# Will this change to a Trainium2 kernel pass its check?

The kernel runs 3 model parts in a row (gemma1b, dsv2, olmo1) on the 8 cores of one Trainium2 chip. It is written with Tile and Bass and kept as a source tree under src/, which a build step joins into one file. The check builds it, runs it in the instruction-level simulator with the race detector on, and compares the outputs with a reference. The source before the change passes.

## The change

~~~diff
--- a/src/gemma1b/out.py
+++ b/src/gemma1b/out.py
@@ -75,7 +75,8 @@
 def _send(k, g, scale, ready):
     k.dve.wait(k.m["x1 gained", g], ready)
     a = tt(k.dve, k.sb[f"h_src{g}"][:], norm_room(k, g)[1], over_tiles(scale, KT), ALU.mult)
-    k.m["hT", g] = k.exchange.gather(k.sb[f"hT{g}"][:], k.sb[f"h_src{g}"][:], "R p k t -> S p R k t", after=[a])
+    before = [k.m["hT", 0]] if g == 1 else []
+    k.m["hT", g] = k.exchange.gather(k.sb[f"hT{g}"][:], k.sb[f"h_src{g}"][:], "R p k t -> S p R k t", after=[a, *before])
     return a
 def second_end(k, g, bank):
     scale = k.sb["n_scale"][:, own(g)]
--- a/src/gemma1b/turn_x.py
+++ b/src/gemma1b/turn_x.py
@@ -1,7 +1,6 @@
 import concourse.bass as bass
 from src.common.kit import ACT, ALU, F32
-from src.common.norms import over_tokens
-from src.common.ops import activate, copy, mm, rsqrt, ts, tt, turn
+from src.common.ops import activate, copy, mm, rsqrt, ts, turn
 from src.gemma1b.config import EPS, KT, OWN
 SHARE = (0, 2, 4, 6, 8)
 TURN = (0, 7, 6)
@@ -22,9 +21,10 @@
     k.pe.wait(k.m["x"][2], k.banks.free[bank])
     for kt in tiles_:
         t = turn(k, k.banks.turn(bank, 128, 128, 128 * (kt - 4 * n)), k.sb["x_tok"][:, 2, bass.ds(kt, 128, step=KT)], k.c["ident"], mark=kt == tiles_[-1])
-    k.dve.wait(t)
-    src = k.banks.turn(bank, 128, 128 * len(tiles_)).rearrange("p (k t) -> p k t", k=len(tiles_))
-    e = tt(k.dve, k.sb["xT"][:, 4 * n : tiles_[-1] + 1, 256:384], src, over_tokens(k.g["g_a"][:, 4 * n : tiles_[-1] + 1], 128), ALU.mult)
+    k.act.wait(t, k.m["g_a"])
+    for kt in tiles_:
+        src, gain = k.banks.turn(bank, 128, 128, 128 * (kt - 4 * n)), k.g["g_a"][:, kt : kt + 1]
+        e = activate(k, k.sb["xT"][:, kt, 256:384], src, ACT.Copy, scale=gain)
     k.banks.free[bank] = e
     k.m.setdefault("xT rest", []).append(e)
 def pick(k):
--- a/src/phases/attention.py
+++ b/src/phases/attention.py
@@ -13,9 +13,9 @@
     inputs.load_tables(k)
     act_tables.use(k, "exp")
     consts.fill(k)
-    inputs.load_own(k)
     inputs.pad(k)
     consts.load_gains(k)
+    inputs.load_own(k)
     consts.load_rotation(k)
     d_inputs.load_small(k)
     consts.load_tables(k)
@@ -29,7 +29,7 @@
     inputs.load_x48(k)
     for k0 in (0, 3, 6):
         inputs.load_up(k, "w_up", 0, k0, k0 + 3)
-    inputs.load_up(k, "w_gate", 1, 0, 5)
+    inputs.load_up(k, "w_gate", 1, 0, 9)
 def turn_and_project_keys(k):
     warm(k, 8, 5)
     consts.first_gain(k)
@@ -50,15 +50,16 @@
         qkv.keys(k, kt)
 def first_queries(k):
     turn_x.token_ew(k, 0, 2)
+    turn_x.own_ew(k, 0, 7)
+    warm(k, 4, 2)
     qkv.scales(k, "k", 0)
     qkv.rotate(k, "k", 0, 0)
-    qkv.project(k, "q", 0)
-    turn_x.own_ew(k, 0, 7)
     qkv.scales(k, "k", 1)
     qkv.rotate(k, "k", 1, 1)
+    qkv.project(k, "q", 0)
+    qkv.scales(k, "q", 0)
+    tables.build_queries(k, 1, 0)
     qkv.turn_rotated(k, "k", 0, 0)
-    tables.build_queries(k, 1, 0)
-    qkv.scales(k, "q", 0)
     qkv.turn_rotated(k, "k", 1, 1)
     qkv.rotate(k, "q", 0, 0)
     turn_x.token_squares(k, 2)
@@ -67,51 +68,48 @@
     qkv.project(k, "v", 0)
     qkv.turn_rotated(k, "q", 0, 0)
     qkv.values(k, 0)
+    turn_x.turn_rest(k, 1, 4)
     attend.scores(k, 0, 2)
+    attend.softmax(k, 0, 2)
     qkv.project(k, "v", 1)
-    turn_x.turn_rest(k, 1, 6)
-    turn_x.turn_rest(k, 2, 4)
+    turn_x.turn_rest(k, 2, 6)
     qkv.values(k, 1)
-    attend.softmax(k, 0, 2)
     turn_x.token_ew(k, 2, 3)
     qkv.project(k, "k", 2)
     attend.turn_probs(k, 0, 5)
     qkv.scales(k, "k", 2)
     attend.mix(k, 0, 7)
-    qkv.rotate(k, "k", 2, 1)
+    qkv.project(k, "q", 1)
     out.partial(k, 0, ((0, 0, 3, False), (2, 3, 2, True), (3, 5, 2, False), (5, 7, 2, True)))
 def second_queries(k):
+    qkv.rotate(k, "k", 2, 1)
     turn_x.own_ew(k, 1, 7)
-    qkv.project(k, "q", 1)
     tables.build_queries(k, 1, 1)
-    qkv.turn_rotated(k, "k", 2, 1)
     qkv.scales(k, "q", 1)
     qkv.rotate(k, "q", 1, 0)
+    qkv.project(k, "v", 2)
+    qkv.turn_rotated(k, "k", 2, 1)
+    qkv.values(k, 2)
     consts.turn_gains(k, 5)
-    turn_x.own_x(k, 0)
-    qkv.project(k, "v", 2)
-    qkv.turn_rotated(k, "q", 1, 0)
-    attend.scores(k, 1, 3)
-    qkv.values(k, 2)
-    attend.softmax(k, 1, 3)
+    turn_x.own_x(k, 2)
 def residual(k):
     out.over_heads(k, 0, 0)
-    out.first_norm(k, 0, 6)
+    out.first_norm(k, 0, 3)
     out.second_start(k, 0)
-    attend.turn_probs(k, 1, 4)
+    qkv.turn_rotated(k, "q", 1, 0)
     out.second_squares(k, 0)
     out.second_start(k, 1)
     out.second_end(k, 0, 7)
-    attend.mix(k, 1, 5)
     out.second_squares(k, 1)
-    out.second_end(k, 1, 6)
-    out.partial(k, 1, ((2, 0, 5, False), (3, 5, 4, True)))
+    attend.scores(k, 1, 3)
+    out.second_end(k, 1, 5)
+    attend.softmax(k, 1, 3)
 def gemma1b_attention(k):
     first_loads(k)
     turn_and_project_keys(k)
     first_queries(k)
-    inputs.load_up(k, "w_gate", 1, 5, 9, k.m["w parts", 0].ready)
-    inputs.load_up(k, "w_up", 1, 0, 9)
+    inputs.load_up(k, "w_up", 1, 0, 9, k.m["w parts", 0].ready)
+    d_inputs.load_kv(k)
     second_queries(k)
     residual(k)
     act_tables.use(k, "gelu")
--- a/src/phases/mlp.py
+++ b/src/phases/mlp.py
@@ -1,13 +1,12 @@
 from src.common import act_tables
 from src.dsv2 import fold
 from src.dsv2 import inputs as d_inputs
-from src.gemma1b import finish, inputs, mlp, out
+from src.gemma1b import attend, finish, inputs, mlp, out
 UP = ((0, 2), (1, 3))
 def stream_for_dsv2(k):
-    d_inputs.load_kv(k, [k.m["hT", 0], k.m["kr", "q", 1], k.m["xo"]])
-    inputs.load_down(k, 0, 3)
+    inputs.load_down(k, 0, 3, k.m["hT", 1].ready)
     inputs.load_down(k, 3, 7)
-    d_inputs.load_tiles(k, "w_q", 0, 16)
+    d_inputs.load_tiles(k, "w_q", 0, 16, [k.m["head scale", "q", 1], k.m["xo"]])
     d_inputs.load_tiles(k, "w_lift", 0, 4)
     d_inputs.load_tiles(k, "w_o", 0, 16)
 def gemma1b_down(k, g, banks=(0, 1, 2)):
@@ -15,11 +14,13 @@
         mlp.down_part(k, g, c, banks[c], c == 1)
 def last_group(k, n):
     return {
-        1: [lambda: fold.turn_tables(k, 7)],
-        4: [lambda: out.late_residual(k, 0, 4, 5)],
-        6: [lambda: out.late_residual(k, 1, 4, 5)],
-        7: [lambda: out.late_residual(k, 2, 4, 5)],
-        8: [lambda: out.late_residual(k, 3, 4, 5)],
+        0: [lambda: attend.turn_probs(k, 1, 4), lambda: attend.mix(k, 1, 5)],
+        1: [lambda: out.partial(k, 1, ((6, 0, 5, False), (7, 5, 4, True)))],
+        3: [lambda: fold.turn_tables(k, 7)],
+        9: [lambda: out.late_residual(k, 0, 4, 5)],
+        11: [lambda: out.late_residual(k, 1, 4, 5)],
+        12: [lambda: out.late_residual(k, 2, 4, 5)],
+        13: [lambda: out.late_residual(k, 3, 4, 5)],
     }.get(n, [])
 def gemma1b_mlp(k):
     up = lambda g, j: mlp.up_tile(k, g, j, UP[j % 2])
@@ -28,7 +29,7 @@
         up(g, j)
         for step in last_group(k, n):
             step()
-        for i in {7: (0,), 8: (1, 2), 9: (3, 4), 10: (5,), 11: (6,), 12: (7,), 13: (8,)}.get(n, ()):
+        for i in {2: (0,), 3: (1,), 4: (2, 3), 5: (4, 5), 6: (6,), 7: (7,), 8: (8,)}.get(n, ()):
             fold.fold_tile(k, "wkv", i)
     act_tables.use(k, "exp")
     d_inputs.pad(k, [k.m["x1", 2], k.m["y_attn", 1]])
~~~

## Review

The diff reorders src/phases/attention.py and changes PSUM bank numbers in several calls, such as turn_x.turn_rest, turn_x.own_x and out.first_norm. The first question is which order of steps first_queries in src/phases/attention.py holds before the change, so that the moved calls can be placed against their neighbours.

~~~text
$ cat -n src/phases/attention.py | sed -n '1,80p'
1	from src.common import act_tables, consts
2	from src.common.warm import warm
3	from src.dsv2 import inputs as d_inputs
4	from src.gemma1b import attend, inputs, out, qkv, tables, turn_x
5	def first_loads(k):
6	    k.read_core_index()
7	    consts.load_ident(k)
8	    inputs.load_x(k, 0)
9	    consts.load_gain(k)
10	    inputs.load_x(k, 1)
11	    inputs.load_head_gains(k)
12	    inputs.load_keys(k)
13	    inputs.load_tables(k)
14	    act_tables.use(k, "exp")
15	    consts.fill(k)
16	    inputs.load_own(k)
17	    inputs.pad(k)
18	    consts.load_gains(k)
19	    consts.load_rotation(k)
20	    d_inputs.load_small(k)
21	    consts.load_tables(k)
22	    k.exchange.prime()
23	    inputs.load_qkv(k, "w_q", k.m["x"][1])
24	    inputs.load_qkv(k, "w_v")
25	    inputs.load_last_x(k)
26	    inputs.load_out(k)
27	    for k0 in (0, 3, 6):
28	        inputs.load_up(k, "w_gate", 0, k0, k0 + 3)
29	    inputs.load_x48(k)
30	    for k0 in (0, 3, 6):
31	        inputs.load_up(k, "w_up", 0, k0, k0 + 3)
32	    inputs.load_up(k, "w_gate", 1, 0, 5)
33	def turn_and_project_keys(k):
34	    warm(k, 8, 5)
35	    consts.first_gain(k)
36	    turn_x.pick(k)
37	    turn_x.token_squares(k, 0)
38	    for kt in range(9):
39	        turn_x.turn_tile(k, kt)
40	        if kt > 2:
41	            qkv.keys(k, kt - 3)
42	        if kt == 2:
43	            turn_x.token_squares(k, 1)
44	            warm(k, 4, 5)
45	        if kt == 4:
46	            tables.spread_gains(k, 1)
47	        if kt > 4:
48	            tables.build_keys(k, 1, kt - 5)
49	    for kt in range(6, 9):
50	        qkv.keys(k, kt)
51	def first_queries(k):
52	    turn_x.token_ew(k, 0, 2)
53	    qkv.scales(k, "k", 0)
54	    qkv.rotate(k, "k", 0, 0)
55	    qkv.project(k, "q", 0)
56	    turn_x.own_ew(k, 0, 7)
57	    qkv.scales(k, "k", 1)
58	    qkv.rotate(k, "k", 1, 1)
59	    qkv.turn_rotated(k, "k", 0, 0)
60	    tables.build_queries(k, 1, 0)
61	    qkv.scales(k, "q", 0)
62	    qkv.turn_rotated(k, "k", 1, 1)
63	    qkv.rotate(k, "q", 0, 0)
64	    turn_x.token_squares(k, 2)
65	    turn_x.token_scales(k, 0, 3)
66	    turn_x.turn_rest(k, 0, 6)
67	    qkv.project(k, "v", 0)
68	    qkv.turn_rotated(k, "q", 0, 0)
69	    qkv.values(k, 0)
70	    attend.scores(k, 0, 2)
71	    qkv.project(k, "v", 1)
72	    turn_x.turn_rest(k, 1, 6)
73	    turn_x.turn_rest(k, 2, 4)
74	    qkv.values(k, 1)
75	    attend.softmax(k, 0, 2)
76	    turn_x.token_ew(k, 2, 3)
77	    qkv.project(k, "k", 2)
78	    attend.turn_probs(k, 0, 5)
79	    qkv.scales(k, "k", 2)
80	    attend.mix(k, 0, 7)
~~~

Lines 51 to 80 give the old order: project q 0 at line 55 came before own_ew at line 56 and before rotate k 1 at line 58; the change moves project q 0 behind both and project q 1 into first_queries. The question is which banks and waits qkv.project, scales, rotate and turn_rotated use.

~~~text
$ cat -n src/gemma1b/qkv.py | sed -n '1,80p'
1	import concourse.bass as bass
2	from src.common.kit import ACT, ALU, F32
3	from src.common.ops import activate, copy, mm, rsqrt, stt, tt, turn
4	from src.gemma1b.config import KT
5	BANK = {("k", 0): 2, ("k", 1): 3, ("k", 2): 4, ("q", 0): 5, ("q", 1): 6, ("v", 0): 7, ("v", 1): 0, ("v", 2): 1}
6	def _mm(k, what, i, kt):
7	    w, n = k.sb[f"w_{what}"][:, kt, :], _rows(what, i)
8	    if what == "q":
9	        x = k.sb["xT"][:, kt, bass.ds(k.pe_parity + 256 * i, n, step=2)]
10	    else:
11	        x = k.sb["xT"][:, kt, 128 * i : 128 * i + 128]
12	    return mm(k, k.banks.acc(BANK[what, i], n, 256), x, w, kt == 0, kt == KT - 1, mark=kt == KT - 1)
13	def keys(k, kt):
14	    k.pe.wait(k.m["xT"][kt], k.m["w_k"], [k.banks.free[BANK["k", i]] for i in range(2)])
15	    for i in range(2):
16	        k.m["proj", "k", i] = _mm(k, "k", i, kt)
17	def project(k, what, i):
18	    late = i == 2 or (what, i) == ("q", 1)
19	    k.pe.wait(k.m["xT rest" if late else "xT"], k.m[f"w_{what}"], k.banks.free[BANK[what, i]])
20	    for kt in range(KT):
21	        k.m["proj", what, i] = _mm(k, what, i, kt)
22	def values(k, i):
23	    bank = BANK["v", i]
24	    k.act.wait(k.m["proj", "v", i], k.m["r", i])
25	    e = activate(k, k.sb["v"][:, i, :], k.banks.acc(bank, 128, 256), ACT.Copy, scale=k.sb["x_r"][:, i : i + 1])
26	    k.banks.free[bank] = e
27	    k.m.setdefault("v", []).append(e)
28	def _rows(what, i):
29	    return 64 if (what, i) == ("q", 1) else 128
30	def _scale(k, what, i):
31	    n, at = _rows(what, i), i + 3 * (what == "q")
32	    return k.sb["h_ssq"][0:n, at : at + 1], k.sb["h_rr"][0:n, at : at + 1]
33	def scales(k, what, i):
34	    sb, n = k.sb, _rows(what, i)
35	    if "h_ssq" not in sb.tensors:
36	        sb.tiny("h_ssq", [128, 5], F32), sb.tiny("h_rr", [128, 5], F32)
37	    src, (ssq, rr) = k.banks.acc(BANK[what, i], n, 256), _scale(k, what, i)
38	    k.act.wait(k.m["proj", what, i], k.m.get("junk"))
39	    a = k.m["junk"] = activate(k, sb["junk"][0:n, 0, 0:256], src, ACT.Square, accum=ssq)
40	    ew, ew_ready = (sb["x_ew"], k.m["ew", i]) if what == "k" else (sb["q_ew"], k.m["q ew", i])
41	    k.act.wait(a, ew_ready)
42	    k.m["head scale", what, i] = rsqrt(k, rr, rr, ssq, 1.0 / 256, ew[0:n, i : i + 1])
43	def rotate(k, what, i, slot):
44	    sb, dve, pool, n = k.sb, k.dve, k.pool, _rows(what, i)
45	    src, (_, rr) = k.banks.acc(BANK[what, i], n, 256), _scale(k, what, i)
46	    dve.wait(k.m["head scale", what, i], k.m["table", what] if what == "k" else k.m["table", what, i], k.m.get(("t free", slot)))
47	    c, s = "c" + what, "s" + what
48	    t1, t2, kr = sb["t1"][0:n, slot, :], sb["t2"][0:n, slot, :], sb["kr"][0:n, slot, :]
49	    stt(dve, t1, src, rr, sb[c][0:n, i, :], ALU.mult, ALU.mult)
50	    a = stt(dve, t2, src, rr, sb[s][0:n, i, :], ALU.mult, ALU.mult)
51	    k.banks.free[BANK[what, i]] = a
52	    pool.wait(a, k.m.get(("kr free", slot)))
53	    tt(pool, kr[:, 0:128], t1[:, 0:128], t2[:, 128:256], ALU.subtract)
54	    k.m["t free", slot] = k.m["kr", what, i] = tt(pool, kr[:, 128:256], t1[:, 128:256], t2[:, 0:128], ALU.add)
55	def turn_rotated(k, what, i, slot):
56	    sb, n, bank = k.sb, _rows(what, i), BANK[what, i]
57	    k.pe.wait(k.m["kr", what, i], k.banks.free[bank])
58	    for half in (0, 1):
59	        t = turn(k, k.banks.turn(bank, 128, n, n * half), sb["kr"][0:n, slot, 128 * half : 128 * half + 128], k.c["ident"][0:n, 0:n], mark=half == 1)
60	    k.m["kr free", slot] = t
61	    k.dve.wait(t)
62	    e = copy(k.dve, sb[f"{what}T"][:, :, 128 * i : 128 * i + n], k.banks.turn(bank, 128, 2 * n).rearrange("p (h t) -> p h t", h=2))
63	    k.banks.free[bank] = e
64	    k.m.setdefault(f"{what}T", []).append(e)
~~~

qkv.py line 5 puts projection k 0 in bank 2, filled by keys at lines 13 to 16 and read by scales at line 39 and rotate at lines 49 and 50. The diff puts warm(k, 4, 2) between those fills and reads. The question is what src/common/warm.py, imported at line 2 of attention.py, does with the arguments 4 and 2, and which waits it takes.

~~~text
$ cat -n src/common/warm.py | sed -n '1,30p'
1	from src.common.ops import mm
2	def warm(k, n, bank):
3	    k.pe.wait(k.m["ones"], k.banks.free[bank])
4	    ones = k.sb["ones"][:]
5	    for _ in range(n):
6	        t = mm(k, k.banks.acc(bank, 128, 512), ones, ones.unsqueeze(1).to_broadcast([128, 4, 128]), True, True, mark=_ == n - 1)
7	    k.banks.free[bank] = t
~~~

warm.py lines 3 to 7 write all 512 columns of bank 2 with start set, after a wait on ones and banks.free[2]; rotate k 0 sets the latter only later, at qkv.py line 51. Open hazards: bank 2 clobbered or raced, new load waits that may block, and tiles placed by load order. The question is where banks.acc, free, wait and mark are defined.

~~~text
$ grep -rnE '^class |def (acc|wait|mm|turn|activate|tt|gather|load_kv|load_tiles|load_down|load_up|token_ew|own_ew|prime|use|tiny|own_x|queue|done)\(|free = |tile_pool|race|def ready|ready =|skip_' src
src/gemma1b/inputs.py:38:def load_up(k, name, part, k0, k1, after=()):
src/gemma1b/inputs.py:42:def load_down(k, k0, k1, after=()):
src/gemma1b/turn_x.py:38:def token_ew(k, i0, i1):
src/gemma1b/turn_x.py:55:def own_ew(k, i, bank):
src/gemma1b/turn_x.py:65:def own_x(k, bank):
src/gemma1b/finish.py:8:    y, ready = total(k, g, bank)
src/gemma1b/finish.py:23:    ready = [k.m["y0 sq", g], k.m["twos"]]
src/gemma1b/qkv.py:40:    ew, ew_ready = (sb["x_ew"], k.m["ew", i]) if what == "k" else (sb["q_ew"], k.m["q ew", i])
src/common/finished.py:1:class Finished:
src/common/finished.py:13:    def done(self):
src/common/act_tables.py:2:def use(k, name):
src/common/kit.py:14:class Kit:
src/common/arena.py:5:class Arena:
src/common/arena.py:20:    def tiny(self, name, shape, dtype):
src/common/banks.py:2:class Banks:
src/common/banks.py:6:        self.free = [None] * 8
src/common/banks.py:7:    def acc(self, b, n, cols, first=0):
src/common/banks.py:9:    def turn(self, b, n, cols, first=0):
src/common/stream.py:4:class Stream:
src/common/lanes.py:1:class Mark:
src/common/lanes.py:4:class Lane:
src/common/lanes.py:9:    def done(self, inst):
src/common/lanes.py:14:    def wait(self, *marks):
src/common/consts.py:24:class Batch:
src/common/ops.py:2:def mm(k, out, lhsT, rhs, start, stop, mark=False):
src/common/ops.py:5:def turn(k, out, in_, ident, mark=False):
src/common/ops.py:8:def activate(k, out, in_, func, scale=1.0, bias=None, accum=None):
src/common/ops.py:13:def tt(lane, out, a, b, op):
src/common/exchange.py:4:class Exchange:
src/common/exchange.py:16:        mark.ready = after
src/common/exchange.py:19:    def prime(self):
src/common/exchange.py:25:    def gather(self, out, in_, word, after=()):
src/dsv2/inputs.py:11:def load_kv(k, after=()):
src/dsv2/inputs.py:15:def load_tiles(k, name, k0, k1, after=()):
src/dsv2/inputs.py:18:def load_up(k, name, k0, k1, after):
src/dsv2/inputs.py:29:def load_down(k, hidden, after):
src/build.py:43:class Module:
~~~

The grep places Lane.wait and done in src/common/lanes.py, Banks in src/common/banks.py, and shows load_kv with a default for after; exchange.py line 16 sets a ready field on a mark. The question is whether a wait in lanes.py is an explicit engine wait on a semaphore count.

~~~text
$ cat -n src/common/lanes.py | sed -n '1,60p'
1	class Mark:
2	    def __init__(self, sem, value):
3	        self.sem, self.value = sem, value
4	class Lane:
5	    def __init__(self, tc, eng, name):
6	        self.eng, self.name = eng, name
7	        self.sem = tc.alloc_semaphore(f"lane_{name}")
8	        self.count, self.seen = 0, {}
9	    def done(self, inst):
10	        inst.then_inc(self.sem, 1)
11	        self.count += 1
12	        self.last = Mark(self.sem, self.count)
13	        return self.last
14	    def wait(self, *marks):
15	        want = {}
16	        for m in flat(marks):
17	            if m.value > max(want.get(id(m.sem), (0,))[0], self.seen.get(id(m.sem), 0)):
18	                want[id(m.sem)] = (m.value, m.sem)
19	        for key, (value, sem) in want.items():
20	            self.eng.wait_ge(sem, value)
21	            self.seen[key] = value
22	def flat(marks):
23	    for m in marks:
24	        if m is None:
25	            continue
26	        if isinstance(m, (list, tuple)):
27	            yield from flat(m)
28	        else:
29	            yield m
~~~

The same grep places Banks at src/common/banks.py line 2 with free set to None for 8 banks at line 6. The question is whether banks.acc and banks.turn return fixed views of one PSUM tensor per bank number, so that bank 2 of warm and bank 2 of projection k 0 are the same memory, and who allocates it.

~~~text
$ cat -n src/common/banks.py | sed -n '1,30p'
1	from concourse import mybir
2	class Banks:
3	    def __init__(self, nc):
4	        self.f32 = [nc.alloc_psum_tensor(f"bank{b}", [128, 512], mybir.dt.float32) for b in range(8)]
5	        self.bf16 = [t.bitcast(mybir.dt.bfloat16) for t in self.f32]
6	        self.free = [None] * 8
7	    def acc(self, b, n, cols, first=0):
8	        return self.f32[b][0:n, first : first + cols]
9	    def turn(self, b, n, cols, first=0):
10	        return self.bf16[b][0:n, first : first + cols]
~~~

lanes.py lines 15 to 21 issue an explicit wait_ge per semaphore, for the highest requested mark not yet seen, and banks.py lines 4 and 8 give fixed raw tensors, so warm and projection k 0 share bank 2 from column 0. The question is whether own_ew, which the diff puts just before warm, or token_ew gives the Activation engine a later mark of the tensor engine before scales k 0 reads.

~~~text
$ cat -n src/gemma1b/turn_x.py | sed -n '8,80p'
8	def turn_tile(k, kt):
9	    b = TURN[kt % 3]
10	    k.pe.wait(k.m["ident"], k.banks.free[b])
11	    for i in range(2):
12	        k.pe.wait(k.m["x"][i])
13	        t = turn(k, k.banks.turn(b, 128, 128, 128 * i), k.sb["x_tok"][:, i, bass.ds(kt, 128, step=KT)], k.c["ident"], mark=i == 1)
14	    out, src, gain = k.sb["xT"][:, kt, 0:256], k.banks.turn(b, 128, 256), k.g["g_a"][:, kt : kt + 1]
15	    lane = k.dve if kt in SHARE else k.act
16	    lane.wait(t, k.m["g_a"])
17	    e = ts(k.dve, out, src, gain, ALU.mult) if kt in SHARE else activate(k, out, src, ACT.Copy, scale=gain)
18	    k.banks.free[b] = e
19	    k.m.setdefault("xT", []).append(e)
20	def turn_rest(k, n, bank):
21	    tiles_ = range(4 * n, min(4 * n + 4, KT))
22	    k.pe.wait(k.m["x"][2], k.banks.free[bank])
23	    for kt in tiles_:
24	        t = turn(k, k.banks.turn(bank, 128, 128, 128 * (kt - 4 * n)), k.sb["x_tok"][:, 2, bass.ds(kt, 128, step=KT)], k.c["ident"], mark=kt == tiles_[-1])
25	    k.dve.wait(t)
26	    src = k.banks.turn(bank, 128, 128 * len(tiles_)).rearrange("p (k t) -> p k t", k=len(tiles_))
27	    e = tt(k.dve, k.sb["xT"][:, 4 * n : tiles_[-1] + 1, 256:384], src, over_tokens(k.g["g_a"][:, 4 * n : tiles_[-1] + 1], 128), ALU.mult)
28	    k.banks.free[bank] = e
29	    k.m.setdefault("xT rest", []).append(e)
30	def pick(k):
31	    k.m["pick"] = copy(k.dve, k.sb.tiny("pick", [128, 64], F32)[:], k.c["ident"][:, bass.ds(k.dve_pid % 2, 64, step=2)])
32	def token_squares(k, i):
33	    sb = k.sb
34	    if i == 0:
35	        sb.tiny("x_ssq", [128, 3], F32)
36	    k.act.wait(k.m["x"][i])
37	    k.m["x_ssq", i] = activate(k, sb["junk"][:, i, :], sb["x_tok"][:, i, :], ACT.Square, accum=sb["x_ssq"][:, i : i + 1])
38	def token_ew(k, i0, i1):
39	    sb, c = k.sb, slice(i0, i1)
40	    if i0 == 0:
41	        for n in ("x_w", "x_r", "x_ew"):
42	            sb.tiny(n, [128, 3], F32)
43	    k.dve.wait([k.m["x_ssq", i] for i in range(i0, i1)])
44	    a = ts(k.dve, sb["x_w"][:, c], sb["x_ssq"][:, c], 1.0 / 1152, ALU.mult, EPS, ALU.add)
45	    k.dve.wait(a)
46	    b = ts(k.dve, sb["x_ew"][:, c], sb["x_w"][:, c], EPS, ALU.mult)
47	    for i in range(i0, i1):
48	        k.m["ew", i] = b
49	def token_scales(k, i0, i1):
50	    sb, r = k.sb, k.sb["x_r"][:, i0:i1]
51	    k.act.wait([k.m["x_ssq", i] for i in range(i0, i1)], k.m["eps"])
52	    e = rsqrt(k, r, r, sb["x_ssq"][:, i0:i1], 1.0 / 1152, sb["eps"][:])
53	    for i in range(i0, i1):
54	        k.m["r", i] = e
55	def own_ew(k, i, bank):
56	    sb, n = k.sb, 64 * (2 - i)
57	    if i == 0:
58	        sb.tiny("q_ew", [128, 2], F32)
59	    out = k.banks.acc(bank, n, 1)
60	    for part, j in enumerate((0, 1) if i == 0 else (2,)):
61	        k.pe.wait(k.m["ew", j], k.m["pick"], k.banks.free[bank])
62	        t = mm(k, out[64 * part : 64 * part + 64, :], sb["pick"][:], sb["x_ew"][:, j : j + 1], True, True, mark=True)
63	    k.dve.wait(t)
64	    k.m["q ew", i] = k.banks.free[bank] = copy(k.dve, sb["q_ew"][0:n, i : i + 1], out)
65	def own_x(k, bank):
66	    k.pe.wait(k.m["x48"], k.banks.free[bank])
67	    for kt in range(KT):
68	        t = turn(k, k.banks.turn(bank, 128, OWN, OWN * kt), k.sb["x48"][:, 128 * kt : 128 * kt + 128], k.c["ident"][0:48, 0:48], mark=kt == KT - 1)
69	    k.dve.wait(t)
70	    k.m["xo"] = k.banks.free[bank] = copy(k.dve, k.sb["xo"][:], k.banks.turn(bank, 128, 432).rearrange("p (k t) -> p k t", k=KT))
~~~

turn_x.py lines 63 to 64 and 43 to 48 put the results of own_ew and token_ew on the vector engine, and the matmul of own_ew precedes warm, so those lines give Activation no mark later than warm. Slot order is another hazard, since the diff moves load_kv without its waits and gives waits to the first load_down and to the load_tiles of w_q. The question is what Stream in src/common/stream.py, found by the earlier grep, allocates and waits for.

~~~text
$ cat -n src/common/stream.py | sed -n '1,60p'
1	from src.common.lanes import Mark
2	def tiles(dram, k0, k1, p=128):
3	    return dram[p * k0 : p * k1, :].rearrange("(k p) c -> p k c", p=p)
4	class Stream:
5	    def __init__(self, k, depth=16):
6	        self.k, self.depth, self.count = k, depth, 0
7	        self.ring = [k.tc.alloc_semaphore(f"stream{i}") for i in range(depth)]
8	    def load(self, out, in_, after=()):
9	        sp = self.k.sp
10	        sp.wait(after)
11	        turn, slot = divmod(self.count, self.depth)
12	        self.count += 1
13	        if turn:
14	            sp.wait(Mark(self.ring[slot], 16 * turn))
15	        sp.eng.dma_start(out=out, in_=in_).then_inc(self.ring[slot], 16)
16	        return Mark(self.ring[slot], 16 * (turn + 1))
~~~

stream.py lines 9 to 15 show an explicit DMA queue order: the loads wait for after and for the ring slot 16 loads earlier. It names no memory tiles. The question is where load_up and load_down in src/gemma1b/inputs.py, named in the diff, write, since the diff now loads w_gate part 1 tiles 5 to 8 early without w parts.

~~~text
$ cat -n src/gemma1b/inputs.py | sed -n '1,60p'
1	import numpy as np
2	import concourse.bass as bass
3	from src.common.consts import NEVER, Batch, inline
4	from src.common.stream import tiles
5	from src.gemma1b.config import FF, GROUPS, HIDDEN, KT, PAD, PARTS, WINDOW
6	def masks():
7	    out = []
8	    for p in (0, 1):
9	        gap = np.arange(p, 384, 2)[:, None] - np.arange(384)[None, :]
10	        out.append(np.where((gap >= 0) & (gap < WINDOW), 0.0, NEVER))
11	    return np.stack(out, axis=1)
12	def load_x(k, *tiles_):
13	    x = k.ins["gemma1b_x"].rearrange("(i p) d -> p i d", p=128)
14	    for i in tiles_:
15	        batch = Batch(k, k.act, f"x{i}")
16	        batch.load(k.sb["x_tok"][:, i, :], x[:, i, :])
17	        k.m.setdefault("x", []).append(batch.mark())
18	def load_last_x(k):
19	    k.m["x"].append(k.stream.load(k.sb["x_tok"][:, 2, :], k.ins["gemma1b_x"][256:384, :]))
20	def _by_row(k, name):
21	    return k.sb[name][:], k.ins[f"gemma1b_{name}"].rearrange("(p k) c -> p k c", k=KT)
22	def load_keys(k):
23	    batch = Batch(k, k.act, "w_k")
24	    batch.load(*_by_row(k, "w_k"))
25	    k.m["w_k"] = batch.mark()
26	def load_qkv(k, name, after=()):
27	    k.m[name] = k.stream.load(*_by_row(k, name), after)
28	def load_tables(k):
29	    batch = Batch(k, k.act, "cos")
30	    for name in ("cos", "sin"):
31	        batch.load(k.sb[name][:], k.ins[f"gemma1b_{name}"].rearrange("(i p) d -> p i d", p=128))
32	    k.m["cos"] = batch.mark()
33	def load_x48(k):
34	    x, x48 = k.ins["gemma1b_x"], k.sb["x48"]
35	    k.m["x48"] = [k.stream.load(x48[16 * g : 16 * g + 16, :], x[bass.ds(k.sp_pid * 16 + 128 * g, 16), :]) for g in range(GROUPS)]
36	def load_out(k):
37	    k.m["w_o"] = k.stream.load(k.sb["w_o"][:], tiles(k.ins["gemma1b_w_o"], 0, 2))
38	def load_up(k, name, part, k0, k1, after=()):
39	    c0, c1 = PARTS[part]
40	    out = k.sb[name][:, FF * k0 : FF * k1].rearrange("p (k c) -> p k c", c=FF)[:, :, c0:c1]
41	    k.m.setdefault((name, part), []).append(k.stream.load(out, tiles(k.ins[f"gemma1b_{name}"], k0, k1)[:, :, c0:c1], after))
42	def load_down(k, k0, k1, after=()):
43	    down, n, full = k.ins["gemma1b_w_down"], HIDDEN[-1][1], min(k1, 6)
44	    if k0 < full:
45	        k.m.setdefault("w_down", []).append(k.stream.load(k.sb["w_down"][:, k0:full, :], tiles(down, k0, full), after))
46	    if k1 == 7:
47	        k.m.setdefault("w_down", []).append(k.stream.load(k.sb["w_down"][0:n, 6, :], down[768:864, :], after))
48	def pad(k):
49	    for name in ("w_gate", "w_up"):
50	        k.m["pad"] = k.pool.done(k.nc.gpsimd.memset(k.sb[name][:, KT * FF : KT * FF + PAD], 0.0))
51	def load_head_gains(k):
52	    batch = Batch(k, k.act, "gemma_gains")
53	    for i, name in enumerate(("g_kn", "g_qn")):
54	        batch.load(k.sb["head_gains"][0:1, 256 * i : 256 * i + 256], k.ins[f"gemma1b_{name}"].rearrange("(a c) -> a c", a=1))
55	    k.m["g_n"] = batch.mark()
56	def load_own(k):
57	    sb, c = k.sb, Batch(k, k.pool, "gemma_own")
58	    own, mask = bass.ds(k.pool_pid % 2, 1), inline(k, "gemma_mask", masks())
59	    for name in ("cos", "sin"):
60	        src, t = k.ins[f"gemma1b_{name}"].rearrange("(i two) d -> i two d", two=2), sb[f"{name}_q"]
~~~

inputs.py lines 38 to 47 store into named tensors w_gate, w_up and w_down, and do not say where these lie or who shares their bytes. The question is where w_gate, w_up and w_down are placed, and which marks the w parts wait in the diff stands for.

~~~text
$ grep -rnE 'w_gate|w parts|"w_down|wkv|"x_tok"|"w_v"|"head scale"|"kr", "q"|place|\.free\[2\]' src
src/olmo1/plan.py:2:def place(k):
src/main.py:10:        "gemma1b_w_q": (None, HEADS), "gemma1b_w_o": (HEADS, None), "gemma1b_w_gate": (None, ALL), "gemma1b_w_up": (None, ALL), "gemma1b_w_down": (ALL, None),
src/main.py:12:        "dsv2_w_gate": (None, ALL), "dsv2_w_up": (None, ALL), "dsv2_w_down": (ALL, None),
src/main.py:19:    gemma_plan.place(k)
src/main.py:20:    dsv2_plan.place(k)
src/main.py:21:    olmo1_plan.place(k)
src/gemma1b/inputs.py:16:        batch.load(k.sb["x_tok"][:, i, :], x[:, i, :])
src/gemma1b/inputs.py:19:    k.m["x"].append(k.stream.load(k.sb["x_tok"][:, 2, :], k.ins["gemma1b_x"][256:384, :]))
src/gemma1b/inputs.py:45:        k.m.setdefault("w_down", []).append(k.stream.load(k.sb["w_down"][:, k0:full, :], tiles(down, k0, full), after))
src/gemma1b/inputs.py:47:        k.m.setdefault("w_down", []).append(k.stream.load(k.sb["w_down"][0:n, 6, :], down[768:864, :], after))
src/gemma1b/inputs.py:49:    for name in ("w_gate", "w_up"):
src/gemma1b/mlp.py:6:    for w, bank in zip(("w_gate", "w_up"), banks):
src/gemma1b/mlp.py:11:        if w == "w_gate":
src/gemma1b/mlp.py:19:    for w, bank, out in (("w_gate", banks[0], sb["gate2"]), ("w_up", banks[1], sb[f"hid{g}"])):
src/gemma1b/mlp.py:42:    pe.wait(k.m["w_down"], k.banks.free[bank])
src/gemma1b/mlp.py:46:            t = mm(k, k.banks.acc(bank, 128, 128, 128 * (m - 3 * c)), sb["w_down"][0:size, j, 128 * m : 128 * m + 128], sb[f"hid{g}"][0:size, j, :],
src/gemma1b/turn_x.py:13:        t = turn(k, k.banks.turn(b, 128, 128, 128 * i), k.sb["x_tok"][:, i, bass.ds(kt, 128, step=KT)], k.c["ident"], mark=i == 1)
src/gemma1b/turn_x.py:24:        t = turn(k, k.banks.turn(bank, 128, 128, 128 * (kt - 4 * n)), k.sb["x_tok"][:, 2, bass.ds(kt, 128, step=KT)], k.c["ident"], mark=kt == tiles_[-1])
src/gemma1b/turn_x.py:37:    k.m["x_ssq", i] = activate(k, sb["junk"][:, i, :], sb["x_tok"][:, i, :], ACT.Square, accum=sb["x_ssq"][:, i : i + 1])
src/gemma1b/plan.py:4:def place(k):
src/gemma1b/plan.py:6:    row("A", 0, ("x_tok", [128, 3, 1152], BF), ("xT", [128, 9, 384], BF), ("w_k", [128, 9, 256], BF), ("w_v", [128, 9, 256], BF),
src/gemma1b/plan.py:9:    row("B", 0, ("w_gate", [128, KT * FF + PAD], BF), ("w_up", [128, KT * FF + PAD], BF), ("w_down", [128, 7, 1152], BF))
src/gemma1b/qkv.py:42:    k.m["head scale", what, i] = rsqrt(k, rr, rr, ssq, 1.0 / 256, ew[0:n, i : i + 1])
src/gemma1b/qkv.py:46:    dve.wait(k.m["head scale", what, i], k.m["table", what] if what == "k" else k.m["table", what, i], k.m.get(("t free", slot)))
src/gemma1b/out.py:6:def partial(k, a, places):
src/gemma1b/out.py:10:    for bank, m0, count, on_act in places:
src/gemma1b/out.py:23:    k.m["w parts", a] = k.exchange.scatter(flat("w_dst"), flat("w_src"), "R p S f -> S p R f", after=parts)
src/gemma1b/out.py:25:    k.pe.wait(k.m["w parts", a], k.banks.free[bank])
src/phases/mlp.py:7:    d_inputs.load_kv(k, [k.m["hT", 0], k.m["kr", "q", 1], k.m["xo"]])
src/phases/mlp.py:32:            fold.fold_tile(k, "wkv", i)
src/phases/attention.py:24:    inputs.load_qkv(k, "w_v")
src/phases/attention.py:28:        inputs.load_up(k, "w_gate", 0, k0, k0 + 3)
src/phases/attention.py:32:    inputs.load_up(k, "w_gate", 1, 0, 5)
src/phases/attention.py:113:    inputs.load_up(k, "w_gate", 1, 5, 9, k.m["w parts", 0].ready)
src/dsv2/inputs.py:12:    kv, raw = tiles(k.ins["dsv2_w_kv"], 0, 16), k.sb["d_wkv_raw"]
src/dsv2/inputs.py:13:    k.m["d_wkv_raw"] = [k.stream.load(raw[:, :, 0:128], kv[:, :, bass.ds((k.sp_pid // 2) * 128, 128)], after),
src/dsv2/project.py:11:    k.pe.wait(k.m["yr", g], k.m["d_wkv"], k.banks.free[bank])
src/dsv2/project.py:13:        mm(k, out[:, 0:64], sb["d_wkv"][:, kt, 0:128], y[:, bass.ds(k.pe_parity * 4, 4), kt, :], kt == 0, kt == YT - 1)
src/dsv2/project.py:15:        t = mm(k, out[:, 64:192], sb["d_wkv"][:, kt, 64:192], y[:, :, kt, :], kt == 0, kt == YT - 1, mark=kt == YT - 1)
src/dsv2/plan.py:3:def place(k):
(52 lines in all)
~~~

gemma1b/plan.py line 9 puts w_gate, w_up and w_down in row B side by side, and out.py line 23 makes w parts the mark of the scatter in partial. dsv2/inputs.py line 13 loads d_wkv_raw, whose wait on hT, kr and xo the diff drops. The question is where d_wkv_raw lies in the placement rows and which tiles share those bytes.

~~~text
$ grep -rnE '\("[a-zA-Z_0-9]+", \[[0-9A-Za-z_]+,|row\(' src
src/olmo1/project.py:6:    temp = sb.tiny("o_rot_t", [128, 128], F32)
src/olmo1/project.py:10:    k.m["o_rot"] = stt(dve, sb.tiny("o_rot", [128, 128], BF)[:], k.c["swap128"], k.g["sin"], temp[:], ALU.mult, ALU.add)
src/olmo1/project.py:12:    k.m["ones_f"] = k.pool.done(k.nc.gpsimd.memset(sb.tiny("ones_f", [128, 1], F32)[:], 1.0))
src/olmo1/project.py:31:    scale = sb.tiny("o_scale", [128, 48], F32)
src/olmo1/plan.py:4:    row("B", 0, ("o_kT", [128, 96, 128], BF), ("o_w", [128, 16, 768], BF))
src/olmo1/plan.py:5:    row("C", 0, ("o_keys", [128, 4, 16, 128], BF))
src/olmo1/plan.py:6:    at = row("C", 0, ("o_v0", [128, 64, 128], BF), ("y1T", [128, 8, 2, 48], BF), ("o_c", [128, 16, 48], BF), ("o_sq", [128, 16, 48], BF),
src/olmo1/plan.py:7:             ("o_mix", [128, 8, 2, 48], BF))
src/olmo1/plan.py:9:    row("D", 36864, ("o_v1", [128, 16, 128], BF))
src/olmo1/plan.py:10:    at = row("D", 46272, ("o_v2", [128, 16, 128], BF), ("o_wo", [128, 16, 256], BF))
src/olmo1/plan.py:12:    at = row("D", 40960, ("o_e", [96, 128], F32), ("o_p", [96, 128], BF), ("o_pT", [128, 96], BF), ("o_qk", [128, 4, 48], BF),
src/olmo1/plan.py:13:             ("o_vT", [128, 96], F32), ("o_q", [128, 96], BF), ("o_qxk", [128, 96], F32))
src/olmo1/plan.py:15:    row("D", 25600, ("o_cg", [128, 16, 48], BF))
src/olmo1/plan.py:16:    row("D", 31232, ("o_s", [128, 96], F32))
src/olmo1/out.py:9:    y2 = sb.tiny("y2b", [128, 2, 48], BF)
src/olmo1/out.py:13:    tok = k.sb.tiny("y2_tok", [48, 256], BF)
src/gemma1b/inputs.py:20:def _by_row(k, name):
src/gemma1b/inputs.py:24:    batch.load(*_by_row(k, "w_k"))
src/gemma1b/inputs.py:27:    k.m[name] = k.stream.load(*_by_row(k, name), after)
src/gemma1b/turn_x.py:31:    k.m["pick"] = copy(k.dve, k.sb.tiny("pick", [128, 64], F32)[:], k.c["ident"][:, bass.ds(k.dve_pid % 2, 64, step=2)])
src/gemma1b/turn_x.py:35:        sb.tiny("x_ssq", [128, 3], F32)
src/gemma1b/turn_x.py:58:        sb.tiny("q_ew", [128, 2], F32)
src/gemma1b/plan.py:6:    row("A", 0, ("x_tok", [128, 3, 1152], BF), ("xT", [128, 9, 384], BF), ("w_k", [128, 9, 256], BF), ("w_v", [128, 9, 256], BF),
src/gemma1b/plan.py:7:        ("w_q", [128, 9, 256], BF), ("w_o", [128, 2, 1152], BF),
src/gemma1b/plan.py:9:    row("B", 0, ("w_gate", [128, KT * FF + PAD], BF), ("w_up", [128, KT * FF + PAD], BF), ("w_down", [128, 7, 1152], BF))
src/gemma1b/plan.py:10:    row("C", 22656, ("junk", [128, 3, 1152], BF), ("x48", [48, 1152], BF))
src/gemma1b/plan.py:11:    at = row("D", 0, ("mask", [128, 2, 384], BF), ("cos", [128, 3, 128], BF), ("sin", [128, 3, 128], BF), ("head_gains", [1, 512], BF),
src/gemma1b/plan.py:12:             ("ck", [128, 3, 256], F32), ("sk", [128, 3, 256], F32), ("cq", [128, 2, 256], F32), ("sq", [128, 2, 256], F32),
src/gemma1b/plan.py:13:             ("kT", [128, 2, 384], BF), ("qT", [128, 2, 192], BF), ("v", [128, 3, 256], BF), ("t1", [128, 2, 256], F32),
src/gemma1b/plan.py:14:             ("t2", [128, 2, 256], F32), ("kr", [128, 2, 256], BF), ("prob", [128, 2, 384], F32), ("probn", [128, 2, 384], BF),
src/gemma1b/plan.py:15:             ("probT", [128, 3, 192], BF))
src/gemma1b/plan.py:16:    at = row("D", at, ("mixT", [128, 2, 192], BF), ("cos_q", [128, 2, 128], BF), ("sin_q", [128, 2, 128], BF))
src/gemma1b/plan.py:18:    at = row("D", 32768, ("xo", [128, KT, OWN], BF), ("x1", [128, KT, OWN], F32), ("nsq", [128, KT, OWN], BF), ("yg", [128, KT, OWN], F32))
src/gemma1b/plan.py:20:        at = row("D", at, (f"h_src{g}", [128, KT, EACH], BF), (f"yr_src{g}", [128, KT + 2, EACH], BF))
src/gemma1b/plan.py:21:    at = row("D", at, ("y0_tok", [16, 1152], BF))
src/gemma1b/plan.py:24:        row("D", BLOCK * g + 4096, (f"y_src{g}", [128, 8, KT, EACH], BF), (f"y_dst{g}", [128, 8, KT, EACH], BF))
src/gemma1b/plan.py:25:    row("D", BLOCK * 2, ("hT2", [128, 8, KT, EACH], BF), ("hid2", [128, 7, 128], BF), ("gate2", [128, 7, 128], BF))
src/gemma1b/plan.py:26:    at = row("D", 43712, *((f"hT{g}", [128, 8, KT, EACH], BF) for g in (0, 1)), *((f"hid{g}", [128, 7, 128], BF) for g in (0, 1)),
src/gemma1b/plan.py:27:             ("act1", [128, 2, 128], BF))
src/gemma1b/qkv.py:36:        sb.tiny("h_ssq", [128, 5], F32), sb.tiny("h_rr", [128, 5], F32)
(72 lines in all)
~~~

Those rows put x48 in row C and kr in row D but do not show d_wkv_raw (40 of 72 lines printed), so the load_kv overlap stays open. The hazard in bank 2 weighs more. Since nothing read orders the matmuls of warm with the Square of scales, the question is whether lib/ shows a detector rule for unordered PSUM accesses.

~~~text
$ grep -rnE '[Rr]ace.?(detect|condition|check)|detect_race|happens.before|vector.?clock' lib/concourse
(library or docs, not printed)
~~~

The listing printed no rule for PSUM. The placement of d_wkv_raw and the deadlock hazard stay open. The remaining question is whether the check reports the unordered accesses to bank 2.

## Verdict

1. The change puts warm(k, 4, 2) in first_queries between the keys projections and scales k 0.
2. Projection k 0 lives in bank 2 (qkv.py line 5). keys fills it; scales reads it on Activation (line 39), and rotate reads it on the vector engine (lines 49 and 50), setting banks.free[2] only at line 51.
3. Before, the printed first_queries put no tensor-engine write of bank 2 between keys and those reads. Now warm (warm.py lines 3 to 7) waits for ones and the old banks.free[2], then writes all 512 columns of the same raw tensor (banks.py lines 4 and 8), over columns 0 to 255 of the live projection.
4. The wait of scales at line 38 takes proj k 0, a mark made before warm. The ew mark comes from the vector engine (turn_x.py lines 43 to 48). own_ew precedes warm and hands its result to the vector engine. lanes.py line 20 waits for requested marks alone. Nothing read orders Square against warm; the data is destroyed too, but the detector likely raises first.
5. kr slots: the new order keeps turn_rotated k 1 before rotate k 2 in slot 1, and line 52 waits for kr free: closed.
6. Open: load_kv without its waits, since the placement of d_wkv_raw was not seen (it could be a second race); moved attend and out steps, and the gather order, for deadlock. Both weigh less than step 4.

Forecast: data race.

## The check

~~~text
tile_stack_gemma1b_dsv2_olmo1.py: 47 modules, 1829 lines
E   concourse.bass_interp.WorkerRaceCondition: Worker process crashed during simulation: 1 (exit code 1), 2 (exit code 1), 3 (exit code 1), 4 (exit code 1), 5 (exit code 1), 6 (exit code 1), 7 (exit code 1), 8 (exit code 1)
E   Worker 1 raised bass_rust.PsumBankConflict: PSUM bank conflict (core 0): PE WRITE(bank2) and the earlier Activation READ(bank2) both use PSUM bank 2, partitions 0-31, and nothing orders them: the earlier instruction is Activation instruction #16 and engine PE is only synchronized with Activation instructions through #15. Two engines may not access one 2048-byte PSUM bank within the same 32-partition quadrant at the same time, reads included and whether or not their bytes overlap (here partitions 0-127 on Activation and 0-127 on PE): the bank is one single-ported RAM per partition and the hardware does not arbitrate. On trn2 the NEFF runs to completion and NRT reports TRAINIUM_NC_ERROR_TYPE_PSUM_COLLISION (NRT_EXEC_COMPLETED_WITH_ERR, code 1004), a colliding read can return corrupted data and a colliding Activation or DVE write is mostly dropped; measured for every pairing of a PE write, an Activation read or write and a DVE read or write in one block, clean across quadrants and across banks. Order the two with a semaphore wait, or put them on different banks. (neuron-cc's schedul
E   Prior Instruction I-437 : ACT Activation wait:S[lane_pe]>=13 out=[dt.bfloat16@timed_kernel/junk_107_set:[[3456, 128], [1, 256]], dt.float32@timed_kernel/h_ssq_434_set:[[5, 128], [1, 1]]] in=[dt.float32@bank2_set:[[512, 128], [1, 256]], 0, 1, 0] func=ActivationFunctionType.Square  update:S[lane_act]++1 layer=timed_kernel
E   Current Instruction I-430 :  PE Matmult out=[dt.float32@bank2_set:[[512, 128], [1, 512]]] in=[dt.bfloat16@timed_kernel/ones_255_set:[[128, 128], [0, 4], [1, 128]], dt.bfloat16@timed_kernel/ones_255_set:[[128, 128], [1, 128]]] start_tensor_calc=True stop_tensor_calc=True tile_size=(128, 128) tile_position=(0, 0)  layer=timed_kernel
E   Prior READ AP: PhysicalAccessPattern(ap=[[512, 128], [1, 256]], offset=0, dtype=dt.float32, dynamic_ap_info=None, memref='bank2', memsetref='bank2_set', shape_register=None, bass_ap=None)
E   Current WRITE AP: PhysicalAccessPattern(ap=[[512, 128], [1, 512]], offset=0, dtype=dt.float32, dynamic_ap_info=None, memref='bank2', memsetref='bank2_set', shape_register=None, bass_ap=None)
E   Prior Instruction Traceback:
E     File "test_sim_stack_gemma1b_dsv2_olmo1.py", line 1161, in test_tile_stack_gemma1b_dsv2_olmo1
E       _rtest()
E     File "test_sim_stack_gemma1b_dsv2_olmo1.py", line 867, in test_tile_stack_gemma1b_dsv2_olmo1
E       _ret = tile_stack_gemma1b_dsv2_olmo1_kernel(tc, ins, outs)
E     File "src/main.py:26, in tile_stack_gemma1b_dsv2_olmo1_kernel
E       schedule__run(k)
E     File "src/schedule.py:3, in schedule__run
E       phases_attention__gemma1b_attention(k)
E     File "src/phases/attention.py:110, in phases_attention__gemma1b_attention
E       phases_attention__first_queries(k)
E     File "src/phases/attention.py:55, in phases_attention__first_queries
E       gemma1b_qkv__scales(k, "k", 0)
E     File "src/gemma1b/qkv.py:39, in gemma1b_qkv__scales
E       a = k.m["junk"] = common_ops__activate(k, sb["junk"][0:n, 0, 0:256], src, common_kit__ACT.Square, accum=ssq)
E     File "src/common/ops.py:10, in common_ops__activate
E       return k.act.done(k.nc.scalar.activation(out, in_, func, scale=scale, accum_out=accum, **kw))
E   Current Instruction Traceback:
E     File "test_sim_stack_gemma1b_dsv2_olmo1.py", line 1161, in test_tile_stack_gemma1b_dsv2_olmo1
E       _rtest()
E     File "test_sim_stack_gemma1b_dsv2_olmo1.py", line 867, in test_tile_stack_gemma1b_dsv2_olmo1
E       _ret = tile_stack_gemma1b_dsv2_olmo1_kernel(tc, ins, outs)
E     File "src/main.py:26, in tile_stack_gemma1b_dsv2_olmo1_kernel
E       schedule__run(k)
E     File "src/schedule.py:3, in schedule__run
E       phases_attention__gemma1b_attention(k)
E     File "src/phases/attention.py:110, in phases_attention__gemma1b_attention
E       phases_attention__first_queries(k)
E     File "src/phases/attention.py:54, in phases_attention__first_queries
E       common_warm__warm(k, 4, 2)
E     File "src/common/warm.py:6, in common_warm__warm
E       t = common_ops__mm(k, k.banks.acc(bank, 128, 512), ones, ones.unsqueeze(1).to_broadcast([128, 4, 128]), True, True, mark=_ == n - 1)
E     File "src/common/ops.py:3, in common_ops__mm
E       inst = k.nc.tensor.matmul(out, lhsT=lhsT, rhs=rhs, start=start, stop=stop)
E   (The other workers' errors are in this exception's `raised`, and on stderr.)
1 failed
~~~

## Finding the cause

The check names a PsumBankConflict in bank 2: Matmult I-430 of warm (attention.py line 54) against Square I-437 of scales k 0 (qkv.py line 39), with no order between them. The question is whether another bank is idle at line 54: which calls of the changed first_queries and of turn_and_project_keys name bank 5, used by the two older warm calls.

~~~text
$ cat -n src/phases/attention.py | sed -n '33,112p'
33	def turn_and_project_keys(k):
34	    warm(k, 8, 5)
35	    consts.first_gain(k)
36	    turn_x.pick(k)
37	    turn_x.token_squares(k, 0)
38	    for kt in range(9):
39	        turn_x.turn_tile(k, kt)
40	        if kt > 2:
41	            qkv.keys(k, kt - 3)
42	        if kt == 2:
43	            turn_x.token_squares(k, 1)
44	            warm(k, 4, 5)
45	        if kt == 4:
46	            tables.spread_gains(k, 1)
47	        if kt > 4:
48	            tables.build_keys(k, 1, kt - 5)
49	    for kt in range(6, 9):
50	        qkv.keys(k, kt)
51	def first_queries(k):
52	    turn_x.token_ew(k, 0, 2)
53	    turn_x.own_ew(k, 0, 7)
54	    warm(k, 4, 2)
55	    qkv.scales(k, "k", 0)
56	    qkv.rotate(k, "k", 0, 0)
57	    qkv.scales(k, "k", 1)
58	    qkv.rotate(k, "k", 1, 1)
59	    qkv.project(k, "q", 0)
60	    qkv.scales(k, "q", 0)
61	    tables.build_queries(k, 1, 0)
62	    qkv.turn_rotated(k, "k", 0, 0)
63	    qkv.turn_rotated(k, "k", 1, 1)
64	    qkv.rotate(k, "q", 0, 0)
65	    turn_x.token_squares(k, 2)
66	    turn_x.token_scales(k, 0, 3)
67	    turn_x.turn_rest(k, 0, 6)
68	    qkv.project(k, "v", 0)
69	    qkv.turn_rotated(k, "q", 0, 0)
70	    qkv.values(k, 0)
71	    turn_x.turn_rest(k, 1, 4)
72	    attend.scores(k, 0, 2)
73	    attend.softmax(k, 0, 2)
74	    qkv.project(k, "v", 1)
75	    turn_x.turn_rest(k, 2, 6)
76	    qkv.values(k, 1)
77	    turn_x.token_ew(k, 2, 3)
78	    qkv.project(k, "k", 2)
79	    attend.turn_probs(k, 0, 5)
80	    qkv.scales(k, "k", 2)
81	    attend.mix(k, 0, 7)
82	    qkv.project(k, "q", 1)
83	    out.partial(k, 0, ((0, 0, 3, False), (2, 3, 2, True), (3, 5, 2, False), (5, 7, 2, True)))
84	def second_queries(k):
85	    qkv.rotate(k, "k", 2, 1)
86	    turn_x.own_ew(k, 1, 7)
87	    tables.build_queries(k, 1, 1)
88	    qkv.scales(k, "q", 1)
89	    qkv.rotate(k, "q", 1, 0)
90	    qkv.project(k, "v", 2)
91	    qkv.turn_rotated(k, "k", 2, 1)
92	    qkv.values(k, 2)
93	    consts.turn_gains(k, 5)
94	    turn_x.own_x(k, 2)
95	def residual(k):
96	    out.over_heads(k, 0, 0)
97	    out.first_norm(k, 0, 3)
98	    out.second_start(k, 0)
99	    qkv.turn_rotated(k, "q", 1, 0)
100	    out.second_squares(k, 0)
101	    out.second_start(k, 1)
102	    out.second_end(k, 0, 7)
103	    out.second_squares(k, 1)
104	    attend.scores(k, 1, 3)
105	    out.second_end(k, 1, 5)
106	    attend.softmax(k, 1, 3)
107	def gemma1b_attention(k):
108	    first_loads(k)
109	    turn_and_project_keys(k)
110	    first_queries(k)
111	    inputs.load_up(k, "w_up", 1, 0, 9, k.m["w parts", 0].ready)
112	    d_inputs.load_kv(k)
~~~

In the printed lines 33 to 54, bank 5 is named by the two older warm calls, and project q 0 at line 59 fills it after line 54. One hazard from the review stays open: the question is where dsv2/plan.py, listed by the earlier grep, places d_wkv_raw, now loaded without its former waits.

~~~text
$ cat -n src/dsv2/plan.py | sed -n '1,40p'
1	from src.common.kit import BF, F32
2	from src.dsv2.config import FF, GROUPS, PAD
3	def place(k):
4	    row = k.sb.row
5	    row("C", 0, ("d_wq", [128, 9, 384], BF), ("d_wkv", [128, 9, 192], BF), ("d_lift", [128, 4, 512], BF), ("d_wo", [128, 16, 256], BF),
6	        ("d_down", [128, 6, 2048], BF))
7	    at = row("C", 24704, ("d_wq_raw", [128, 16, 384], BF), ("d_wkv_raw", [128, 16, 192], BF))
8	    assert at <= k.sb.at["d_down"] + 5 * 4096
9	    row("A", 0, ("d_gate", [128, 16 * FF + PAD], BF), ("d_up", [128, 16 * FF + PAD], BF))
10	    at = row("D", 43712, *((f"yr{h}", [128, 8, 11, 16], BF) for h in (0, 1)),
11	             *((f"kvT{h}", [128, 512], BF) for h in (0, 1)), *((f"kv_src{h}", [128, 64], BF) for h in (0, 1)),
12	             *((f"k_raw{h}", [128, 128], BF) for h in (0, 1)))
13	    at = row("D", at, ("qn", [128, 2, 256], BF), ("q_raw", [128, 256], BF), ("q_rot", [128, 256], BF), ("d_t1", [128, 128], F32),
14	        ("d_t2", [128, 128], F32), ("d_cosT", [128, 256], BF), ("d_sinT", [128, 256], BF), ("d_mix_src", [128, 2, 128], BF),
15	        ("k_rot", [128, 256], BF), ("kn", [128, 2, 256], BF), ("fold", [128, 384], F32))
16	    assert k.sb.at["fold"] == 58304 and at <= 60096
17	    row("D", 60096, ("x2", [128, 2, 256], F32))
18	    row("D", 0, ("lat_sq0", [128, 4, 128], BF), ("lat_r0", [128, 128], F32), ("d_prob0", [128, 2, 128], F32), ("d_probn0", [128, 2, 128], BF),
19	        ("d_probT0", [128, 2, 128], BF), ("d_v", [128, 2, 256], BF), ("d_mix0", [128, 8, 2, 128], BF))
20	    row("D", 8704, ("lat_sq1", [128, 4, 128], BF), ("lat_r1", [128, 128], F32), ("d_probn1", [128, 2, 256], BF), ("d_probT1", [128, 2, 256], BF))
21	    row("D", 13312, ("d_mix1", [128, 8, 2, 128], BF))
22	    row("D", 17408, ("xg1", [128, 8, 258], BF), ("d_prob1", [128, 2, 256], F32))
23	    row("D", 27136, ("xg0", [128, 8, 258], BF), ("xg_src", [128, 2, 258], BF))
24	    row("D", 12288, ("x2_sq", [128, 2, 256], BF))
25	    row("D", 0, ("r2", [128, 256], F32), ("d_a", [128, 6, 128], BF))
26	    row("D", 3584, ("y1_tok", [128, 2, 256], BF), *((f"d_hid{g}", [128, 6, n], BF) for g, (_, n) in enumerate(GROUPS)), ("y1b", [128, 2, 256], BF))
27	    row("D", 8704, *((f"d_y_src{g}", [128, 8, 2, n], BF) for g, (_, n) in enumerate(GROUPS)))
28	    for g, place_ in enumerate((58560, 43712, 32768)):
29	        row("D", place_, (f"d_y_dst{g}", [128, 8, 2, GROUPS[g][1]], BF))
~~~

d_wkv_raw starts in row C at 24704 + 16 x 384 x 2 = 36992. junk and x48 end at 22656 + 3 x 1152 x 2 + 1152 x 2 = 31872, so it overlaps neither; rows not printed stay open. The question for the run is whether warm in bank 5 removes the conflict and lets the changed order pass.

The check names a PsumBankConflict in bank 2 between the matmul of warm (warm.py line 6) and the Activation Square of scales k 0 (qkv.py line 39). keys has already finished projection k 0 in bank 2 (qkv.py lines 5 and 13 to 16). The inserted line 54, warm(k, 4, 2), then waits for banks.free[2], which still holds its value from before the projection, because rotate k 0 sets it later at qkv.py line 51. Square waits for lane_pe >= 13, the mark of the projection, so neither the Square nor the matmul of warm waits for the other, and warm also overwrites the projection. Bank 5 received the two earlier warm calls (attention.py lines 34 and 44) and is next filled by project q 0 on the same engine at line 59.

~~~diff
--- a/src/phases/attention.py
+++ b/src/phases/attention.py
@@ -51,7 +51,7 @@
 def first_queries(k):
     turn_x.token_ew(k, 0, 2)
     turn_x.own_ew(k, 0, 7)
-    warm(k, 4, 2)
+    warm(k, 4, 5)
     qkv.scales(k, "k", 0)
     qkv.rotate(k, "k", 0, 0)
     qkv.scales(k, "k", 1)
~~~

The bank 2 conflict should go, since warm then writes bank 5 ahead of project q 0, which starts its own accumulation there in tensor-engine order. The kernel likely passes with the rest of the change kept; the moved attend and out steps and rows of memory not printed are the remaining risk.

~~~text
tile_stack_gemma1b_dsv2_olmo1.py: 47 modules, 1829 lines
E   concourse.bass_interp.WorkerRaceCondition: Worker process crashed during simulation: 1 (exit code 1), 2 (exit code 1), 3 (exit code 1), 4 (exit code 1), 5 (exit code 1), 6 (exit code 1), 7 (exit code 1), 8 (exit code 1)
E   Worker 1 raised bass_rust.RaceCondition: Single-core race (core 0)
E   WRITE(timed_kernel/fold_181) without proper synchronization with prior op WRITE(timed_kernel/fold_181) which is Pool instruction #45, but this WRITE is only synchronized with Pool instructions through #44.
E   Prior Instruction I-1004 :  PL TensorCopy wait:S[dsv2_small]>=32 out=[dt.bfloat16@timed_kernel/fold_181_set:[[768, 128], [1, 128]]] in=[dt.bfloat16@timed_kernel/d_cos_287_set:[[64, 128], [0, 4], [1, 32]]]  update:S[lane_pool]++1 layer=timed_kernel
E   Current Instruction I-974 : DVE TensorScalarPtr wait:S[stream0]>=32 out=[dt.float32@timed_kernel/fold_181_set:[[384, 128], [1, 192]]] in=[dt.bfloat16@timed_kernel/d_wkv_raw_160_set+1728:[[3072, 128], [1, 192]], dt.float32@timed_kernel/gains_712_set+36:[[67, 128], [1, 1]]] op0=AluOpType.mult reverse0=False op1=AluOpType.bypass reverse1=False apply_transpose=False is_tensor_scalar_addr=False is_scalar_tensor_tensor=False is_tensor_tensor_scan=False negate_second_output=False  update:S[lane_dve]++1 layer=timed_kernel
E   Prior WRITE AP: PhysicalAccessPattern(ap=[[768, 128], [1, 128]], offset=0, dtype=dt.bfloat16, dynamic_ap_info=None, memref='timed_kernel/fold_181', memsetref='timed_kernel/fold_181_set', shape_register=None, bass_ap=None)
E   Current WRITE AP: PhysicalAccessPattern(ap=[[384, 128], [1, 192]], offset=0, dtype=dt.float32, dynamic_ap_info=None, memref='timed_kernel/fold_181', memsetref='timed_kernel/fold_181_set', shape_register=None, bass_ap=None)
E   Shadow view of prior WRITE:596
E   Shadow view of current WRITE:625
E   Prior Instruction Traceback:
E     File "test_sim_stack_gemma1b_dsv2_olmo1.py", line 1161, in test_tile_stack_gemma1b_dsv2_olmo1
E       _rtest()
E     File "test_sim_stack_gemma1b_dsv2_olmo1.py", line 867, in test_tile_stack_gemma1b_dsv2_olmo1
E       _ret = tile_stack_gemma1b_dsv2_olmo1_kernel(tc, ins, outs)
E     File "src/main.py:26, in tile_stack_gemma1b_dsv2_olmo1_kernel
E       schedule__run(k)
E     File "src/schedule.py:5, in schedule__run
E       phases_mlp__gemma1b_mlp(k)
E     File "src/phases/mlp.py:31, in phases_mlp__gemma1b_mlp
E       step()
E     File "src/phases/mlp.py:19, in <lambda>
E     File "src/dsv2/fold.py:32, in dsv2_fold__turn_tables
E       a = common_ops__copy(k.pool, wide[:, at, i], k.sb[f"d_{name}"][:, i, :].unsqueeze(1).to_broadcast([128, 4, 32]))
E     File "src/common/ops.py:26, in common_ops__copy
E       return lane.done(lane.eng.tensor_copy(out=out, in_=a))
E   Current Instruction Traceback:
E     File "test_sim_stack_gemma1b_dsv2_olmo1.py", line 1161, in test_tile_stack_gemma1b_dsv2_olmo1
E       _rtest()
E     File "test_sim_stack_gemma1b_dsv2_olmo1.py", line 867, in test_tile_stack_gemma1b_dsv2_olmo1
E       _ret = tile_stack_gemma1b_dsv2_olmo1_kernel(tc, ins, outs)
E     File "src/main.py:26, in tile_stack_gemma1b_dsv2_olmo1_kernel
E       schedule__run(k)
E     File "src/schedule.py:5, in schedule__run
E       phases_mlp__gemma1b_mlp(k)
E     File "src/phases/mlp.py:33, in phases_mlp__gemma1b_mlp
E       dsv2_fold__fold_tile(k, "wkv", i)
E     File "src/dsv2/fold.py:15, in dsv2_fold__fold_tile
E       a = common_ops__ts(dve, temp, raw[:, j + 9, :], g[:, j + 9 : j + 10], common_kit__ALU.mult)
E     File "src/common/ops.py:17, in common_ops__ts
E       return lane.done(lane.eng.tensor_scalar(out=out, in0=a, scalar1=s1, scalar2=None, op0=op0))
E   caused by RuntimeError: in instruction I-974: OpDebugInfo(OpDebugInfoData { op_name: None, tensorizer_id: None, filename: Some("tile_stack_gemma1b_dsv2_olmo1.py"), lineno: Some(294), bass_funcname: Some("common_ops__ts"), kernel_name: Some("test_tile_stack_gemma1b_dsv2_olmo1:timed_kernel"), 
E   (The other workers' errors are in this exception's `raised`, and on stderr.)
1 failed
~~~

The bank 2 conflict is gone; the new race is on the tile fold: the Pool copy of turn_tables (fold.py line 32, called from mlp.py line 19) against the vector write of fold_tile (fold.py line 15, called from mlp.py line 33). The question is how both use fold and which marks order them.

~~~text
$ cat -n src/dsv2/fold.py | sed -n '1,60p'
1	from src.common.kit import ACT, ALU, BF
2	from src.common.ops import activate, copy, stt, ts, turn
3	def _pairs(out, src, temp):
4	    if out.shape[1] == 192:
5	        return [(out, src, temp)]
6	    by_head = lambda a: a.rearrange("p (h c) -> p h c", h=2)
7	    return [(by_head(out[:, 0:256]), by_head(src)[:, :, 0:128], by_head(temp)[:, :, 0:128]),
8	            (by_head(out[:, 256:384]), by_head(src)[:, :, 128:192], by_head(temp)[:, :, 128:192])]
9	def fold_tile(k, what, j):
10	    sb, dve, g = k.sb, k.dve, k.g["d_a"]
11	    dest, raw, n = sb[f"d_{what}"], sb[f"d_{what}_raw"], {"wkv": 192, "wq": 384}[what]
12	    temp = sb["fold"][:, 0:n]
13	    dve.wait(k.m.get(f"d_{what}_raw"), k.m.get(("loaded", f"d_{what}_raw")), k.m["gains"], k.m.get("folded"))
14	    if j < 7:
15	        a = ts(dve, temp, raw[:, j + 9, :], g[:, j + 9 : j + 10], ALU.mult)
16	        dve.wait(a)
17	    for out, src, t in _pairs(dest[:, j, :], raw[:, j, :], temp):
18	        if j < 7:
19	            a = stt(dve, out, src, g[:, j : j + 1], t, ALU.mult, ALU.add)
20	        else:
21	            a = ts(dve, out, src, g[:, j : j + 1], ALU.mult)
22	    k.m["folded"] = k.m[f"d_{what}"] = a
23	def fold_lift(k):
24	    k.act.wait(k.m["loaded", "d_lift"], k.m["gains"])
25	    for j in range(4):
26	        k.m["d_lift"] = activate(k, k.sb["d_lift"][:, j, :], k.sb["d_lift"][:, j, :], ACT.Copy, scale=k.g["d_c"][:, j : j + 1])
27	def turn_tables(k, bank):
28	    wide = k.sb["fold"][:].bitcast(BF)[:, 0:512].rearrange("p (a b c d) -> p a b c d", a=2, b=2, c=4)
29	    k.pool.wait(k.m["dsv2_small"])
30	    for at, name in enumerate(("cos", "sin")):
31	        for i in (0, 1):
32	            a = copy(k.pool, wide[:, at, i], k.sb[f"d_{name}"][:, i, :].unsqueeze(1).to_broadcast([128, 4, 32]))
33	    k.pe.wait(a, k.banks.free[bank])
34	    for at in (0, 1):
35	        for i in (0, 1):
36	            src = wide[:, at, i].rearrange("p a b -> p (a b)")
37	            t = turn(k, k.banks.turn(bank, 128, 128, 256 * at + 128 * i), src, k.c["ident"], mark=i == 1)
38	    k.act.wait(t)
39	    from_psum = lambda name, at: k.act.done(k.nc.scalar.copy(k.sb[name][:], k.banks.turn(bank, 128, 256, at)))
40	    from_psum("d_cosT", 0)
41	    k.m["d_tables"] = k.banks.free[bank] = from_psum("d_sinT", 256)
42	    k.m["folded"] = t
~~~

The traceback names mlp.py lines 19, 31 and 33. The question is in which order src/phases/mlp.py calls turn_tables and each fold_tile over the values of n in the changed version.

~~~text
$ cat -n src/phases/mlp.py | sed -n '1,50p'
1	from src.common import act_tables
2	from src.dsv2 import fold
3	from src.dsv2 import inputs as d_inputs
4	from src.gemma1b import attend, finish, inputs, mlp, out
5	UP = ((0, 2), (1, 3))
6	def stream_for_dsv2(k):
7	    inputs.load_down(k, 0, 3, k.m["hT", 1].ready)
8	    inputs.load_down(k, 3, 7)
9	    d_inputs.load_tiles(k, "w_q", 0, 16, [k.m["head scale", "q", 1], k.m["xo"]])
10	    d_inputs.load_tiles(k, "w_lift", 0, 4)
11	    d_inputs.load_tiles(k, "w_o", 0, 16)
12	def gemma1b_down(k, g, banks=(0, 1, 2)):
13	    for c in range(3):
14	        mlp.down_part(k, g, c, banks[c], c == 1)
15	def last_group(k, n):
16	    return {
17	        0: [lambda: attend.turn_probs(k, 1, 4), lambda: attend.mix(k, 1, 5)],
18	        1: [lambda: out.partial(k, 1, ((6, 0, 5, False), (7, 5, 4, True)))],
19	        3: [lambda: fold.turn_tables(k, 7)],
20	        9: [lambda: out.late_residual(k, 0, 4, 5)],
21	        11: [lambda: out.late_residual(k, 1, 4, 5)],
22	        12: [lambda: out.late_residual(k, 2, 4, 5)],
23	        13: [lambda: out.late_residual(k, 3, 4, 5)],
24	    }.get(n, [])
25	def gemma1b_mlp(k):
26	    up = lambda g, j: mlp.up_tile(k, g, j, UP[j % 2])
27	    late = lambda j: mlp.late_tile(k, 2, j, UP[j % 2])
28	    for n, (g, j) in enumerate([(g, j) for js in (range(4), range(4, 7)) for g in (0, 1) for j in js]):
29	        up(g, j)
30	        for step in last_group(k, n):
31	            step()
32	        for i in {2: (0,), 3: (1,), 4: (2, 3), 5: (4, 5), 6: (6,), 7: (7,), 8: (8,)}.get(n, ()):
33	            fold.fold_tile(k, "wkv", i)
34	    act_tables.use(k, "exp")
35	    d_inputs.pad(k, [k.m["x1", 2], k.m["y_attn", 1]])
36	    for n, bank in enumerate((4, 5, 6, 7, 4, 5)):
37	        mlp.down_part(k, n // 3, n % 3, bank, n % 3 == 1)
38	        if n > 2:
39	            fold.fold_tile(k, "wq", n - 3)
40	    d_inputs.zero_down(k)
41	    fold.fold_lift(k)
42	    late(0)
43	    finish.start(k, 0, 7)
44	    fold.fold_tile(k, "wq", 3)
45	    late(1)
46	    finish.end(k, 0, 4)
47	    fold.fold_tile(k, "wq", 4)
48	    late(2)
49	    finish.send(k, 0, 5)
50	    fold.fold_tile(k, "wq", 5)
~~~

fold.py lines 13 and 22 chain fold_tile through the folded mark, but turn_tables at lines 29 to 32 waits for dsv2_small alone before writing fold. mlp.py calls fold_tile 0 at n = 2 and turn_tables at n = 3. Moving turn_tables to n = 2 would put it after partial in bank 7, so the question is how out.partial frees bank 7.

~~~text
$ cat -n src/gemma1b/out.py | sed -n '1,40p'
1	from src.common.kit import ALU, F32
2	from src.common.norms import over_tiles, over_tokens, pooled_end, pooled_start, squares, token_scale
3	from src.common.ops import act_copy, copy, mm, tt
4	from src.gemma1b.attend import ROWS
5	from src.gemma1b.config import D, EACH, KT, OWN
6	def partial(k, a, places):
7	    sb, n, src = k.sb, ROWS[a], k.sb[f"w_src{a}"]
8	    k.pe.wait(k.m["mixT", a], k.m["w_o"])
9	    parts = []
10	    for bank, m0, count, on_act in places:
11	        k.pe.wait(k.banks.free[bank])
12	        for m in range(m0, m0 + count):
13	            for half in (0, 1):
14	                t = mm(k, k.banks.acc(bank, 128, n, n * (m - m0)), sb["w_o"][:, half, 128 * m : 128 * m + 128], sb["mixT"][:, half, 128 * a : 128 * a + n],
15	                       half == 0, half == 1, mark=half == 1)
16	        lane = k.act if on_act else k.dve
17	        lane.wait(t)
18	        out = src[:, :, m0 : m0 + count, :].rearrange("p s m t -> p m s t")
19	        y = k.banks.acc(bank, 128, n * count).rearrange("p (m s t) -> p m s t", m=count, s=8)
20	        e = k.banks.free[bank] = act_copy(k, out, y) if on_act else copy(k.dve, out, y)
21	        parts.append(e)
22	    flat = lambda name: sb[f"{name}{a}"][:].rearrange("p s m t -> p s (m t)")
23	    k.m["w parts", a] = k.exchange.scatter(flat("w_dst"), flat("w_src"), "R p S f -> S p R f", after=parts)
24	def over_heads(k, a, bank):
25	    k.pe.wait(k.m["w parts", a], k.banks.free[bank])
26	    n = KT * ROWS[a] // 8
27	    for r in (0, 1):
28	        for h in range(4):
29	            src = k.sb[f"w_dst{a}"][:, 2 * h + r].rearrange("p m t -> p (m t)")
30	            t = mm(k, k.banks.acc(bank, 128, n, n * r), k.c["ident"], src, h == 0, h == 3, mark=h == 3)
31	    k.m["y_attn", a] = t
32	def own(g):
33	    return slice(EACH * g, EACH * g + EACH)
34	def norm_room(k, g):
35	    return k.sb["nsq"][:, :, own(g)], k.sb["yg"][:, :, own(g)]
36	def norm_start(k, g, y, ready, gain):
37	    sq, yg = norm_room(k, g)
38	    a = k.m["norm sq", g] = squares(k, y, ready, sq)
39	    k.dve.wait(a, k.m["gains"])
40	    k.m["norm gained", g] = tt(k.dve, yg, y, over_tokens(gain, EACH), ALU.mult)
~~~

out.py line 20 sets banks.free of bank 7 to the mark of its copy, and turn_tables waits for that mark at fold.py line 33, so bank 7 stays ordered if turn_tables runs at n = 2. The question for the run is whether this step order removes the race on fold and whether another fault stands behind it.

The check names two writes to the tile fold: the Pool copy I-1004 of turn_tables (fold.py line 32) and the vector multiply I-974 of fold_tile (fold.py line 15, at offset 1728 = 9 x 192, hence j = 0). The pool wait of turn_tables at line 29 takes dsv2_small, and not folded; the protection is one-sided, since a fold_tile called after turn_tables waits for its folded mark (lines 13 and 42). The change starts fold_tile 0 at n = 2 (mlp.py line 32) but places turn_tables at n = 3 (line 19), so fold_tile 0 finds no folded mark and the two engines write fold unordered. At n = 2 the steps run before the folds (lines 30 to 33), and bank 7 is then free after partial.

~~~diff
--- a/src/phases/mlp.py
+++ b/src/phases/mlp.py
@@ -16,7 +16,7 @@
     return {
         0: [lambda: attend.turn_probs(k, 1, 4), lambda: attend.mix(k, 1, 5)],
         1: [lambda: out.partial(k, 1, ((6, 0, 5, False), (7, 5, 4, True)))],
-        3: [lambda: fold.turn_tables(k, 7)],
+        2: [lambda: fold.turn_tables(k, 7)],
         9: [lambda: out.late_residual(k, 0, 4, 5)],
         11: [lambda: out.late_residual(k, 1, 4, 5)],
         12: [lambda: out.late_residual(k, 2, 4, 5)],
~~~

The race on fold should go, because fold_tile 0 then waits for the transposes of turn_tables, which wait for the Pool copies. The kernel likely passes with the early folds kept; a third fault in the moved attend steps or in unread row overlaps remains possible.

~~~text
tile_stack_gemma1b_dsv2_olmo1.py: 47 modules, 1829 lines
Relative error of output 0 in the simulator: 5.175e-03
Relative error of output 1 in the simulator: 6.810e-03
Relative error of output 2 in the simulator: 7.752e-03
1 passed
~~~

The fix was run again with one part left out at a time (lines of the changed kernel):
- src/phases/attention.py:54: needed; without it: E   concourse.bass_interp.WorkerRaceCondition: Worker process crashed during simulation: 1 (exit code 1), 2 (exit code 1), 3 (exit code 1), 4 (exit code 1), 5 (exit code 1), 6 (exit code 1), 7 (exit c
- src/phases/mlp.py:19: needed; without it: E   concourse.bass_interp.WorkerRaceCondition: Worker process crashed during simulation: 1 (exit code 1), 2 (exit code 1), 3 (exit code 1), 4 (exit code 1), 5 (exit code 1), 6 (exit code 1), 7 (exit c

## Why

The two reported pairs lacked an order. In src/phases/attention.py, warm(k, 4, 2) came after the keys projections and before scales k 0; warm's matmul and the Activation Square did not wait for each other, and the first run reported PsumBankConflict in bank 2. With warm in bank 5, the next run reported RaceCondition on the tile fold: src/phases/mlp.py called fold_tile 0 at n = 2 and turn_tables at n = 3, whose Pool copies wait for dsv2_small, not folded. With turn_tables at n = 2 the run passed; leaving out either edit failed.

The first patch named moved attend and out steps and unprinted rows as the remaining risk, but the change had also put fold_tile 0 ahead of turn_tables.

In these runs, warm in bank 2 between keys and scales k 0 failed, as did fold_tile 0 ahead of turn_tables; the versions with neither passed.

Read before the verdict: src/phases/attention.py:1-80, src/gemma1b/qkv.py:1-80, src/common/warm.py:1-30, src/common/lanes.py:1-60, src/common/banks.py:1-30, src/gemma1b/turn_x.py:8-80, src/common/stream.py:1-60, src/gemma1b/inputs.py:1-60.
